# Will this change to a Trainium2 kernel pass its check?

The kernel runs 3 model parts in a row (f5, fnetb, gmlpl) on the 8 cores of one Trainium2 chip. It is written with Tile and Bass and kept as a source tree under src/, which a build step joins into one file. The check builds it, runs it in the instruction-level simulator with the race detector on, and compares the outputs with a reference. The source before the change passes.

## The change

~~~diff
--- a/src/f5/attention.py
+++ b/src/f5/attention.py
@@ -8,8 +8,8 @@
 def cols(g, q):
     return slice(256 * g + q, 256 * g + 256, 2)
 class Attention:
-    def __init__(self, env, q, k, v):
-        self.env, self.nc, self.q, self.k, self.v = env, env.nc, q, k, v
+    def __init__(self, env, q, k, v, values):
+        self.env, self.nc, self.q, self.k, self.v, self.values = env, env.nc, q, k, v, values
         self.neg, self.rec = env.sb("neg_m", [128, 12]), env.sb("rec", [128, 2, 2, 1], F32)
         self.p = [env.sb(f"p{h}", [128, 6, C.T]) for h in range(2)]
         self.out = {g.name: env.sb(f"mix_{g.name}", [128, g.slots, 128]) for g in (C.LATE, C.EARLY)}
@@ -51,7 +51,7 @@
             self.free[f"e{b}"] = self.weighed[unit] = s.mark("act", exp)
     def product(self, s, unit):
         (h, g), ps = UNITS[unit], self.o_ps[:, 0:260].rearrange("p (q h e) -> p q h e", q=2, h=2)
-        s.need("pe", self.weighed[unit], self.free.get("o"))
+        s.need("pe", self.weighed[unit], self.valued, self.free.get("o"))
         for j in range(2):
             for i in range(6):
                 mm = self.nc.tensor.matmul(ps[:, j, h, :], self.p[h][:, i, cols(g, j)], self.v[:, i, h, :], start=i == 0, stop=i == 5)
@@ -68,11 +68,12 @@
         slots = {1: self.out["late"][:, 0:2], 2: self.out["late"][:, 2:4], 0: self.out["early"][:, 0:2]}
         extras, used = extras
         tiles = [*self.q, *self.k, self.v, self.neg, self.rec, *self.p, *self.s_ps, *self.e_ps, self.m_ps, self.o_ps,
-                 "ident", "zeros", *used]
+                 "ident", "zeros", *self.values.tiles(), *used]
         with Section(self.env, "attention", tiles) as s:
             for j in range(2):
                 self.maximum(s, 0, j)
-            fill(self.env, 5, self.o_ps)
+            self.free["e0"], self.free["e1"] = self.values.finish(s, [e[:].rearrange("p a b -> p (a b)") for e in self.e_ps])
+            self.valued = self.free["e1"]
             self.append(s, 0)
             for j in range(2):
                 self.maximum(s, 1, j)
--- a/src/f5/config.py
+++ b/src/f5/config.py
@@ -19,7 +19,7 @@
 LATE, EARLY = Group("late", 1, 2), Group("early", 0, 1)
 WO = Blocks("wo", 8, D, 4, "f5_mod", "f5_out")
 WUP = Blocks("wup", 8, HID, 1, "f5_mod", "f5_early")
-WDOWN = Blocks("wdown", 16, D, 4, "f5_front", "f5_early")
+WDOWN = Blocks("wdown", 16, D, 4, ["f5_front", "f5_front", "f5_sent", "f5_sent"], "f5_early")
 WEIGHTS = [WO, WUP, WDOWN]
 BUFFERS = {"mod_rows": ([32, 512], F32), "mod_rest": ([32, 2, 512], F32), "got_late": ([128, 4, 128], BF), "got_early": ([128, 2, 128], BF),
            "y_late_all": ([128, 4, 768], BF)}
@@ -27,12 +27,12 @@
 PLAN = [
     ("condr", 256, "start", "f5_front"), ("cond_t", 512, "start", "f5_front"), ("cond_s", 512, "start", "f5_front"),
     ("cond_c", 32, "start", "f5_qkv"), ("bmod", 2048, "start", "f5_qkv"), ("mod_mine", 2048, "start", "f5_front"),
-    ("mod_mine_b", 4096, "f5_mod", "f5_qkv"), ("vT0", 768, "f5_qkv", "f5_qkv"), ("vT1", 768, "f5_qkv", "f5_qkv"), ("mod_rows", 2048, "start", "f5_qkv"), ("mod_rest", 4096, "start", "f5_ffn"),
+    ("mod_mine_b", 4096, "f5_mod", "f5_qkv"), ("vT0", 768, "f5_qkv", "f5_att"), ("vT1", 768, "f5_qkv", "f5_att"), ("mod_rows", 2048, "start", "f5_qkv"), ("mod_rest", 4096, "start", "f5_ffn"),
     ("mod_c", 64, "f5_mod", "f5_qkv"), ("mod1", 32, "f5_mod", "f5_qkv"), ("mod0", 32, "f5_mod", "f5_qkv"),
     ("mod_c2", 64, "f5_att", "f5_att"), ("mod_scale", 32, "f5_att", "f5_early"), ("mod_shift", 32, "f5_att", "f5_early"),
     ("x_st0", 64, "start", "f5_qkv"), ("x_st1", 64, "start", "f5_qkv"), ("x_mv0", 32, "start", "f5_qkv"), ("x_mv1", 32, "start", "f5_qkv"),
     ("xhat0", 2048, "x0", "f5_mod"), ("xhat1", 2048, "x0", "f5_mod"), ("xT0", 6144, "x0", "f5_att"), ("xT1", 6144, "x0", "f5_att"),
-    ("bqkv", 768, "start", "f5_qkv"), ("c_q", 32, "f5_mod", "f5_qkv"), ("c_k", 32, "f5_mod", "f5_qkv"), ("c_v", 32, "f5_mod", "f5_qkv"),
+    ("bqkv", 768, "start", "f5_qkv"), ("c_q", 32, "f5_mod", "f5_qkv"), ("c_k", 32, "f5_mod", "f5_qkv"), ("c_v", 32, "f5_mod", "f5_att"),
     ("cs", 768, "start", "f5_qkv"), ("csT", 1536, "f5_mod", "f5_qkv"), ("rope", 768, "f5_mod", "f5_qkv"),
     ("rope_f", 1536, "start", "f5_qkv"), ("cosT", 1536, "f5_mod", "f5_qkv"), ("sinT", 1536, "f5_mod", "f5_qkv"),
     ("rope_c0", 768, "f5_qkv", "f5_qkv"), ("rope_c1", 768, "f5_qkv", "f5_qkv"),
@@ -41,7 +41,7 @@
     ("k_a0", 1536, "x1", "f5_att"), ("k_a1", 1536, "x1", "f5_att"),
     ("v_a", 1568, "x1", "f5_att"), ("neg_m", 32, "f5_att", "f5_att"),
     ("p0", 9216, "f5_att", "f5_att"), ("p1", 9216, "f5_att", "f5_att"), ("rec", 64, "f5_att", "f5_att"),
-    ("y_late_all", 6144, "start", "f5_early"), ("y_late_end", 2048, "fn1_mix", "gm_in"), ("y_early_all", 4096, "fn1_mix", "gm_in"),
+    ("y_late_all", 6144, "start", "fn1_mix"), ("y_late_end", 2048, "fn1_mix", "gm_in"), ("y_early_all", 4096, "fn1_mix", "gm_in"),
 ]
 for _g, _b in ((LATE, "f5_ffn"), (EARLY, "f5_early")):
     _n, _w = _g.name, _g.W
--- a/src/f5/layer.py
+++ b/src/f5/layer.py
@@ -17,7 +17,7 @@
     own = ("f5_mod", "own_late", lambda env: block.load_rows(env, C.LATE))
     picks = ("f5_mod", "picks", lambda env: env.consts.load_picks(env))
     return [C.WUP.some("f5_w_up", (0, 1)), own, C.WUP.some("f5_w_up", (2, 3)), *rows[:8], C.WUP.some("f5_w_up", (4, 5)), picks,
-            *tables, C.WUP.some("f5_w_up", (6, 7)), *C.WDOWN.entries("f5_w_down"), *rows[8:]]
+            *tables, C.WUP.some("f5_w_up", (6, 7)), C.WDOWN.some("f5_w_down", (0, 1)), *rows[8:], C.WDOWN.some("f5_w_down", (2, 3))]
 def head(env, ex, heads):
     w = env.w
     q, k, v = heads
@@ -43,31 +43,28 @@
     g1, m0 = modulation.gain_and_shift(env, rows)
     rest = modulation.Rest(env, sc, w["wmod"], w["bmod"])
     wk = qkv.scale(env, "k", g1, 5)
-    ck = qkv.column(env, "k", w["bqkv"], m0, 0)
-    projection, values = qkv.Projection(env, xT, *tables), qkv.Values(env, xT, v)
+    ck = qkv.column(env, "k", w["bqkv"], m0, 1)
+    projection = qkv.Projection(env, xT, *tables)
     k0 = projection.begin(wk, 0, 384)
     next(stage)
     for name in ("f5_front", "f5_qkv"):
         env.enter(name)
     wv = qkv.scale(env, "v", g1, 8)
-    cv = qkv.column(env, "v", w["bqkv"], m0, 0)
-    values.project(wv, cv, 0)
+    values = qkv.Values(env, xT, v, wv, qkv.column(env, "v", w["bqkv"], m0, 1))
+    values.first(2)
     wq = qkv.scale(env, "q", g1, 5)
     k1 = projection.begin(wk, 384, 768)
     projection.end(k0, ck, k)
-    rest.take(env)
-    cq = qkv.column(env, "q", w["bqkv"], m0, 0)
+    cq = qkv.column(env, "q", w["bqkv"], m0, 1)
     q1 = projection.begin(wq, 256, 512)
     projection.end(k1, ck, k)
     q2 = projection.begin(wq, 512, 768)
     projection.end(q1, cq, q)
-    values.project(wv, cv, 1)
-    values.turn(0)
+    rest.take(env)
     q0 = projection.begin(wq, 0, 256)
     projection.end(q2, cq, q)
-    values.turn(1)
     projection.end(q0, cq, q)
-    return Attention(env, *heads), rest.send(env, ex)
+    return Attention(env, *heads, values), rest.send(env, ex)
 def run(env, ex):
     w = env.w
     heads = qkv.open_heads(env)
@@ -77,17 +74,19 @@
     side = modulation.Late(env, rest, C.LATE)
     mixed = attention.run(side.extras())
     columns = (side.scale, side.shift, side.scale, side.shift)
-    got = {name: ex.scatter(f"got_{name}", mixed[name][:]) for name in ("late", "early")}
+    got = {"late": ex.scatter("got_late", mixed["late"][:])}
+    env.stream.hold(ex.cc.last_trigger)
+    env.enter("f5_sent")
+    got["early"] = ex.scatter("got_early", mixed["early"][:])
     gates = {"late": [side.gate], "early": []}
     def spread(group, which, name, bank):
         gates[group.name].append(modulation.spread(env, rest, group, which, name, bank))
     warm(env, 7, 6)
-    late = block.run(env, C.LATE, got["late"], w["own_late"], gates["late"], columns, w, (0, 1, 2, 3, 3, 7), 3, 6,
-                     lambda: spread(C.LATE, 5, "gate_f", 5))
+    late = block.run(env, C.LATE, got["late"], w["own_late"], gates["late"], columns, w, (0, 1, 2, 3, 3, 7), 0, 6,
+                     lambda: (spread(C.LATE, 5, "gate_f", 5), next(early)))
     early = block.run(env, C.EARLY, got["early"], w["own_early"], gates["early"], columns, w, (4, 5, 6, 6, 6, 0), 4, 3)
     next(late)
     env.enter("f5_out")
-    next(early)
     next(late)
     next(late)
     env.enter("f5_norm")
--- a/src/f5/modulation.py
+++ b/src/f5/modulation.py
@@ -50,7 +50,7 @@
     return ex.gather("mod_rows", mine[0:128:32, :], "R j c -> S (R j) c")
 class Rest:
     def __init__(self, env, sc, w, b):
-        self.products = [Product(env, f"mod_ps_{i}", (4, 1)[i], which) for i, which in enumerate((ROWS, COLUMNS))]
+        self.products = [Product(env, f"mod_ps_{i}", (4, 0)[i], which) for i, which in enumerate((ROWS, COLUMNS))]
         for product in self.products:
             product.bias(b)
             product.weights(sc, w)
@@ -75,7 +75,7 @@
     return out[:].rearrange("p k (m h) -> p m h k", m=2)[:, m]
 def gain_and_shift(env, rows):
     nc, both = env.nc, env.fp("mod_c", [128, 4, 4])
-    columns(env, env.ps("mod_c_ps", 0, (128, 4, 32))[:], both, rows[:], turned=True)[1]()
+    columns(env, env.ps("mod_c_ps", 1, (128, 4, 32))[:], both, rows[:], turned=True)[1]()
     g1, m0 = env.fp("mod1", [128, 8]), env.sb("mod0", [128, 8])
     nc.vector.tensor_scalar(g1[:].rearrange("p (h k) -> p h k", h=2), vector(both, 1), 1.0, None, ALU.add)
     nc.vector.tensor_copy(m0[:].rearrange("p (h k) -> p h k", h=2), vector(both, 0))
--- a/src/f5/qkv.py
+++ b/src/f5/qkv.py
@@ -36,18 +36,27 @@
         for lo in (0, 384):
             env.nc.scalar.copy(k[h][64:65, lo:lo + 384], env.consts.ones[64:65, 0:384])
 class Values:
-    def __init__(self, env, xT, v):
-        self.env, self.xT, self.v, self.turned = env, xT, v, [env.sb(f"vT{u}", [128, 384]) for u in range(2)]
-    def project(self, w, col, u):
-        ps = self.env.ps(f"v_ps{u}", 2)
+    def __init__(self, env, xT, v, w, col):
+        self.env, self.xT, self.v, self.w, self.col = env, xT, v, w, col
+        self.turned = [env.sb(f"vT{u}", [128, 384]) for u in range(2)]
+    def project(self, ps, u):
         for k in range(8):
-            self.env.nc.tensor.matmul(ps[:, 0:384], w[:, k, :], self.xT[u][:, k, :], start=k == 0, stop=k == 7)
-        self.env.nc.scalar.activation(self.turned[u][:], ps[:, 0:384], ACT.Identity, bias=col[:])
-    def turn(self, u):
-        ps = self.env.ps(f"v_t{u}", 3 + u, (128, 3, 128), BF)
-        for i in range(3):
-            self.env.nc.tensor.transpose(ps[:, i, :], self.turned[u][:, 128 * i:128 * i + 128], self.env.consts.ident[:])
-        self.env.nc.vector.tensor_copy(self.v[:, 3 * u:3 * u + 3, :, 0:64], ps[:].rearrange("p i (h e) -> p i h e", h=2))
+            mm = self.env.nc.tensor.matmul(ps[:, 0:384], self.w[:, k, :], self.xT[u][:, k, :], start=k == 0, stop=k == 7)
+        return mm, lambda: self.env.nc.scalar.activation(self.turned[u][:], ps[:, 0:384], ACT.Identity, bias=self.col[:])
+    def first(self, bank):
+        self.project(self.env.ps("v_ps", bank), 0)[1]()
+    def tiles(self):
+        return [self.xT[1], self.v, self.w, self.col, *self.turned]
+    def finish(self, s, banks):
+        mm, take = self.project(banks[0], 1)
+        s.need("act", s.mark("pe", mm))
+        taken = s.mark("act", take())
+        s.need("pe", taken)
+        ps = banks[1].bitcast(BF)[:, 0:768].rearrange("p (i n) -> p i n", i=6)
+        for i in range(6):
+            mm = self.env.nc.tensor.transpose(ps[:, i, :], self.turned[i // 3][:, 128 * (i % 3):128 * (i % 3) + 128], self.env.consts.ident[:])
+        s.need("act", s.mark("pe", mm))
+        return taken, s.mark("act", self.env.nc.scalar.copy(self.v[:, :, :, 0:64], ps.rearrange("p i (h e) -> p i h e", h=2)))
 class Projection:
     def __init__(self, env, xT, cosT, sinT, rope):
         self.env, self.nc, self.xT, self.tables, self.rope, self.n = env, env.nc, xT, (cosT, sinT), rope, 0
--- a/src/fnetb/config.py
+++ b/src/fnetb/config.py
@@ -17,7 +17,7 @@
 FIRST_BUFFERS = {f"{name}{g}": GATHERED for g in (1, 0) for name in ("m0_all", "m0_got", "x1_all")}
 LAST_BUFFERS = {f"{name}{g}": GATHERED for g in (1, 0) for name in ("m1_all", "m1_got", "y1_all")}
 PLAN = [
-    ("ct_rows", 1024, "f5_mod", "f5_ffn"), ("st_rows", 1024, "f5_mod", "f5_ffn"), ("ct", 1024, "f5_out", "fn1_mix"), ("landed", 32, "fn0_mix", "fn0_mix"),
+    ("ct_rows", 1024, "f5_mod", "f5_ffn"), ("st_rows", 1024, "f5_mod", "f5_ffn"), ("ct", 1024, "f5_out", "fn1_mix"), ("landed", 32, "fn0_mix", "fn1_mix"),
     ("x_next", 1536, "fn0_ffn", "fn1_mix"),
 ]
 for _s, _m, _end in ((0, "fn0_mix", "f5_early"), (1, "fn1_mix", "gm_mix")):
--- a/src/fnetb/layer.py
+++ b/src/fnetb/layer.py
@@ -8,10 +8,12 @@
     *C.WUP[0].entries("fnetb_w_m0up"), *C.WDOWN[0].entries("fnetb_w_m0down"),
     *C.WUP[1].entries("fnetb_w_m1up"), *C.WDOWN[1].entries("fnetb_w_m1down"),
 ]
+def resume(env, tiles, stage):
+    landed = env.sb("landed", [1, 8])
+    env.stream.hold(env.nc.scalar.copy(landed[:], tiles[-1][0:1, 0, 0:8]))
+    env.enter(stage)
 def first(env, ex, every, tiles, own, meanwhile):
-    landed = env.sb("landed", [1, 8])
-    env.stream.hold(env.nc.scalar.copy(landed[:], tiles[0][0:1, 0, 0:8]))
-    env.enter("fn0_mix")
+    resume(env, tiles, "fn0_mix")
     x1 = mixing.run(env, 0, every, tiles, own)
     env.enter("fn0_ffn")
     env.x_next = env.sb("x_next", [64, C.D])
@@ -25,7 +27,7 @@
     meanwhile[1]()
     return lambda s: got[s // 2][:, s % 2, :], list(got.values()), env.x_next
 def last(env, ex, g, x1, banks):
-    return ffn.run(env, ex, 1, g, x1, banks, in_steps=g == 0, keep_warm=7 * g, before=2 * g, wait=3 * g)
+    return ffn.run(env, ex, 1, g, x1, banks, in_steps=g == 0, keep_warm=7 * g, before=2 * g, wait=7 * g)
 def end(stage):
     run_to_end(stage)
 def store_set(env, ex, g):
--- a/src/gmlpl/config.py
+++ b/src/gmlpl/config.py
@@ -7,7 +7,7 @@
 SHARDS = {"gmlpl_g_s0": (EIGHT,), "gmlpl_b_s0": (EIGHT,), "gmlpl_w_out0": (EIGHT, None)}
 WSIDE = Blocks("wside", 8, MINE, 8, "f5_out", "gm_in")
 WGATE = Blocks("wgate", 8, MINE, 8, "f5_out", "gm_in")
-WOUT = Blocks("wout", 3, D, 3, "fn0_mix", "gm_out")
+WOUT = Blocks("wout", 3, D, 3, "fn1_mix", "gm_out")
 WEIGHTS = [WSIDE, WGATE, WOUT]
 BUFFERS = {"h_all": ([128, 2, D], BF), "side_got": ([96, 128], F32), "gm_got": ([128, 2, D], BF), "y2_all": ([128, 2, D], BF)}
 PLAN = [
--- a/src/gmlpl/layer.py
+++ b/src/gmlpl/layer.py
@@ -4,7 +4,7 @@
 BIASES = {"bout": "gmlpl_b_out0"}
 NORM_ROWS = {"g_in": "gmlpl_g_a0", "b_in": "gmlpl_b_a0", "g_s": "gmlpl_g_s0", "b_s": "gmlpl_b_s0"}
 EARLY_LOADS = [("f5_mod", "gm_pos", tables.load_token_weights)]
-LOADS = [("f5_out", "gm_in", tables.input_weights), ("fn0_mix", "gm_out", tables.output_weights)]
+LOADS = [("f5_out", "gm_in", tables.input_weights), ("fn1_mix", "gm_out", tables.output_weights)]
 def run(env, ex, y1):
     w = env.w
     wside, bside, wgate, bgate = w["gm_in"]
--- a/src/schedule.py
+++ b/src/schedule.py
@@ -8,7 +8,7 @@
 from src.f5 import config as f5_config, layer as f5
 from src.fnetb import config as fnetb_config, layer as fnetb, mixing, tables as fnetb_tables
 from src.gmlpl import config as gmlpl_config, layer as gmlpl, tables as gmlpl_tables
-STAGES = ["start", "x0", "x1", "f5_mod", "f5_front", "f5_qkv", "f5_att", "f5_out", "f5_norm", "f5_ffn",
+STAGES = ["start", "x0", "x1", "f5_mod", "f5_front", "f5_qkv", "f5_att", "f5_sent", "f5_out", "f5_norm", "f5_ffn",
           "fn0_mix", "fn0_ffn", "f5_early", "fn1_mix", "fn1_ffn", "fn1_early", "gm_in", "gm_mix", "gm_out", "end"]
 LIMIT = 212800
 def run(tc, ins, outs):
@@ -26,13 +26,14 @@
                 env.consts = consts.Consts(env, lambda: env.enter("start"))
                 env.enter("x0")
                 every, late, early = f5.run(env, ex)
-                fillers = (lambda: (f5.store_late(env, every), next(early), fnetb_tables.affine(env, 0, "b", (2, 3)),
-                                    fnetb_tables.affine(env, 1, "a", (2, 3)), warm(env, 6)), lambda: env.enter("f5_early"))
+                fillers = (lambda: (next(early), fnetb_tables.affine(env, 0, "b", (2, 3)),
+                                    fnetb_tables.affine(env, 1, "a", (2, 3)), warm(env, 12)), lambda: env.enter("f5_early"))
                 x = fnetb.first(env, ex, lambda s: every[:, s, :], [every], late, fillers)
                 early = run_to_end(early)
-                warm(env, 5)
+                warm(env, 7)
             with round_of(env, {**f5_config.REST_BUFFERS, **fnetb_config.LAST_BUFFERS, **gmlpl_config.BUFFERS}) as ex:
-                env.enter("fn1_mix")
+                fnetb.resume(env, x[1], "fn1_mix")
+                f5.store_late(env, every)
                 tail(env, ex, mixing.run(env, 1, *x), late, early)
 def tail(env, ex, x1, late, early):
     env.enter("fn1_ffn")
~~~

## Review

The change moves the second value projection and the transposes into the attention section and shifts several tile lifetimes and stages. This opens the attention code: which engines use e_ps, o_ps and m_ps, and what do the dictionaries free and weighed order before the new finish step runs?

~~~text
$ cat -n src/f5/attention.py | sed -n '1,80p'
1	from concourse import mybir
2	from src.common.env import ACT, ALU, F32
3	from src.common.section import Section
4	from src.common.warm import fill
5	from src.f5 import config as C
6	UNITS = [(h, g) for g in (1, 2, 0) for h in range(2)]
7	BUSY = {4: 3, 5: 3, 6: 2}
8	def cols(g, q):
9	    return slice(256 * g + q, 256 * g + 256, 2)
10	class Attention:
11	    def __init__(self, env, q, k, v):
12	        self.env, self.nc, self.q, self.k, self.v = env, env.nc, q, k, v
13	        self.neg, self.rec = env.sb("neg_m", [128, 12]), env.sb("rec", [128, 2, 2, 1], F32)
14	        self.p = [env.sb(f"p{h}", [128, 6, C.T]) for h in range(2)]
15	        self.out = {g.name: env.sb(f"mix_{g.name}", [128, g.slots, 128]) for g in (C.LATE, C.EARLY)}
16	        self.s_ps = [env.ps(f"s_ps{i}", 2 * i, (128, 2, 512)) for i in range(2)]
17	        self.e_ps = [env.ps(f"e_ps{i}", 4 + i, (128, 2, 256)) for i in range(2)]
18	        self.m_ps, self.o_ps = env.ps("m_ps", 6, (1, 2, 128)), env.ps("o_ps", 7)
19	        self.free = {}
20	        self.maxed, self.rowed, self.weighed, self.multiplied = {}, {}, {}, {}
21	        self.exps = 0
22	    def maximum(self, s, unit, j):
23	        (h, g), ps = UNITS[unit], self.s_ps[j]
24	        s.need("pe", self.free.get(f"s{j}"))
25	        for u in range(2):
26	            mm = self.nc.tensor.matmul(ps[:, u, 0:384], self.q[h][:, cols(g, j)], self.k[h][:, 384 * u:384 * u + 384], start=True, stop=True)
27	        s.need("dve", s.mark("pe", mm))
28	        at = 2 * unit + j
29	        red = self.nc.vector.tensor_reduce(self.neg[:, at:at + 1], ps[:, :, 0:384], mybir.AxisListType.XY, ALU.max, negate=True)
30	        self.free[f"s{j}"] = self.maxed[unit, j] = s.mark("dve", red)
31	    def append(self, s, unit):
32	        h, g = UNITS[unit]
33	        s.need("pe", self.maxed[unit, 0], self.maxed[unit, 1], self.free.get("m"))
34	        for j in range(2):
35	            mm = self.nc.tensor.matmul(self.m_ps[:, j, :], self.neg[:, 2 * unit + j:2 * unit + j + 1], self.env.consts.ident[:], start=True, stop=True)
36	        s.need("act", s.mark("pe", mm))
37	        row = self.q[h][64:65, 256 * g:256 * g + 256].rearrange("a (p q) -> a q p", q=2)
38	        self.free["m"] = self.rowed[unit] = s.mark("act", self.nc.scalar.copy(row, self.m_ps[:]))
39	    def weights(self, s, unit, tiles):
40	        h, g = UNITS[unit]
41	        tokens = slice(256 * g, 256 * g + 256)
42	        for i in tiles:
43	            b = self.exps % 2
44	            self.exps += 1
45	            s.need("pe", self.rowed[unit], self.free.get(f"e{b}"))
46	            for j in range(2):
47	                r = slice(128 * (i + j), 128 * (i + j) + 128)
48	                mm = self.nc.tensor.matmul(self.e_ps[b][:, j, :], self.k[h][:, r], self.q[h][:, tokens], start=True, stop=True)
49	            s.need("act", s.mark("pe", mm))
50	            exp = self.nc.scalar.activation(self.p[h][:, i:i + 2, tokens], self.e_ps[b][:], ACT.Exp, scale=0.125)
51	            self.free[f"e{b}"] = self.weighed[unit] = s.mark("act", exp)
52	    def product(self, s, unit):
53	        (h, g), ps = UNITS[unit], self.o_ps[:, 0:260].rearrange("p (q h e) -> p q h e", q=2, h=2)
54	        s.need("pe", self.weighed[unit], self.free.get("o"))
55	        for j in range(2):
56	            for i in range(6):
57	                mm = self.nc.tensor.matmul(ps[:, j, h, :], self.p[h][:, i, cols(g, j)], self.v[:, i, h, :], start=i == 0, stop=i == 5)
58	        self.multiplied[unit] = s.mark("pe", mm)
59	    def finish(self, s, unit, out):
60	        ps = self.o_ps[:, 0:260].rearrange("p (q h e) -> p q h e", q=2, h=2)
61	        s.need("dve", self.multiplied[unit])
62	        s.need("dve", s.mark("dve", self.nc.vector.reciprocal(self.rec[:], ps[:, :, :, 64:65])))
63	        rec = self.rec[:].to_broadcast([128, 2, 2, 64])
64	        div = self.nc.vector.tensor_tensor(out.rearrange("p q (h e) -> p q h e", h=2), ps[:, :, :, 0:64], rec, ALU.mult)
65	        self.free["o"] = s.mark("dve", div)
66	        return self.free["o"]
67	    def run(self, extras):
68	        slots = {1: self.out["late"][:, 0:2], 2: self.out["late"][:, 2:4], 0: self.out["early"][:, 0:2]}
69	        extras, used = extras
70	        tiles = [*self.q, *self.k, self.v, self.neg, self.rec, *self.p, *self.s_ps, *self.e_ps, self.m_ps, self.o_ps,
71	                 "ident", "zeros", *used]
72	        with Section(self.env, "attention", tiles) as s:
73	            for j in range(2):
74	                self.maximum(s, 0, j)
75	            fill(self.env, 5, self.o_ps)
76	            self.append(s, 0)
77	            for j in range(2):
78	                self.maximum(s, 1, j)
79	            for unit in range(7):
80	                if unit < 6:
~~~

The attention lines show e_ps in banks 4 and 5, read by the scalar engine, and product reading v behind weighed and free["o"], with no need of its own for v; what the free entries order depends on Section. This asks how Section enters and leaves tiles, and what need and mark do.

~~~text
$ cat -n src/common/section.py | sed -n '1,80p'
1	from src.common.stream import Blocks, Row
2	SETS = 3
3	class Section:
4	    def __init__(self, env, name, tiles):
5	        self.env, self.nc, self.name, self.tiles = env, env.nc, name, []
6	        for tile in tiles:
7	            self.touch(tile)
8	        if not hasattr(env, "section_sems"):
9	            env.section_sems = [{e: env.tc.alloc_semaphore(f"sec{i}_{e}") for e in ("pe", "act", "dve")} for i in range(SETS)]
10	            env.sections = 0
11	        self.sems = env.section_sems[env.sections % SETS]
12	        env.sections += 1
13	        self.engines = {"pe": env.nc.tensor, "act": env.nc.scalar, "dve": env.nc.vector}
14	        self.marked = dict.fromkeys(self.sems, 0)
15	        self.seen = {e: dict.fromkeys(self.sems, 0) for e in self.sems}
16	        self.done = {}
17	    def __enter__(self):
18	        self.guard = self.env.tc.tile_critical(name=self.name, done=self.done)
19	        self.guard.__enter__()
20	        return self
21	    def __exit__(self, *error):
22	        for engine, n in self.marked.items():
23	            if n and not error[0]:
24	                self.done.setdefault((self.sems[engine], n), []).extend(t[:] for t in self.tiles)
25	        return self.guard.__exit__(*error)
26	    def touch(self, used):
27	        if isinstance(used, str):
28	            used = [getattr(self.env.consts, used)]
29	        elif isinstance(used, Row):
30	            used = [used.tile, self.env.consts.ones]
31	        elif isinstance(used, Blocks):
32	            used = used.tiles
33	        else:
34	            used = [used]
35	        self.tiles += [tile for tile in used if all(tile is not t for t in self.tiles)]
36	    def mark(self, engine, instruction):
37	        instruction.then_inc(self.sems[engine], 1)
38	        self.marked[engine] += 1
39	        return engine, self.marked[engine]
40	    def need(self, engine, *tokens):
41	        latest = {}
42	        for token in tokens:
43	            if token is not None:
44	                latest[token[0]] = max(latest.get(token[0], 0), token[1])
45	        for source, value in latest.items():
46	            if self.seen[engine][source] < value:
47	                self.engines[engine].wait_ge(self.sems[source], value)
48	                self.seen[engine][source] = value
49	    def last(self, engine):
50	        return engine, self.marked[engine]
51	    def ready(self, token, *tiles):
52	        tiles = [t for tile in tiles for t in (tile.tiles if isinstance(tile, Blocks) else [tile])]
53	        self.done.setdefault((self.sems[token[0]], token[1]), []).extend(t[:] for t in tiles)
~~~

Section shows that marks count per engine on three rotating semaphore sets and that tiles are released through done. This asks where the rest of src/common is defined, the placing of tiles included.

~~~text
$ grep -rnE 'tile_critical|def |^class |hold\(|last_trigger' src/common
src/common/warm.py:2:def warm(env, n, bank=BANK):
src/common/warm.py:5:def fill(env, n, ps):
src/common/section.py:3:class Section:
src/common/section.py:4:    def __init__(self, env, name, tiles):
src/common/section.py:17:    def __enter__(self):
src/common/section.py:18:        self.guard = self.env.tc.tile_critical(name=self.name, done=self.done)
src/common/section.py:21:    def __exit__(self, *error):
src/common/section.py:26:    def touch(self, used):
src/common/section.py:36:    def mark(self, engine, instruction):
src/common/section.py:40:    def need(self, engine, *tokens):
src/common/section.py:49:    def last(self, engine):
src/common/section.py:51:    def ready(self, token, *tiles):
src/common/cores.py:6:def own_rows(tile, dram, first, n_sets, pid, pieces=1):
src/common/arena.py:6:def haste(placed, at, size, a, b):
src/common/arena.py:13:def fit(plan, stages, order, limit):
src/common/arena.py:28:def solve(plan, stages, limit):
src/common/arena.py:39:def peaks(plan, stages):
src/common/arena.py:41:class Arena:
src/common/arena.py:42:    def __init__(self, sbuf, psum, plan, stages, limit):
src/common/arena.py:46:    def tile(self, name, shape, dtype):
src/common/arena.py:53:    def bank(self, name, first, shape=(128, 512), dtype=mybir.dt.float32):
src/common/split.py:6:class Split:
src/common/split.py:7:    def __init__(self, env, tag, n_blocks, banks):
src/common/split.py:10:    def open_banks(self, n=4):
src/common/split.py:13:    def bank(self, s):
src/common/split.py:19:    def turn(self, s, every):
src/common/split.py:33:    def inner(self, s, out, w, n_k, bias, tokens, which=range(3), busy=0):
src/common/split.py:47:    def partial(self, s, part, zT, w, width, tokens):
src/common/split.py:59:def block_in_steps(env, tag, every, wup, bup, wdown, width, banks):
src/common/split.py:70:def block(env, tag, every, wup, bup, wdown, width, banks):
src/common/split.py:79:def fold(env, ps, got, width, bias, extra):
src/common/stream.py:15:class Stream:
src/common/stream.py:16:    def __init__(self, env):
src/common/stream.py:20:    def load(self, tile, pieces, engine=None, run=None):
src/common/stream.py:27:        with self.env.tc.tile_critical(name=f"load{self.n}", done={(sem, 16 * len(pieces)): [tile[:]]}) as section:
src/common/stream.py:33:    def hold(self, ins):
src/common/stream.py:35:    def row(self, name, src):
src/common/stream.py:42:class Row:
src/common/stream.py:43:    def __init__(self, tile, view, ones):
src/common/stream.py:45:    def __call__(self, col, width):
(96 lines in all)
~~~

The grep located the arena in src/common/arena.py. This asks how the arena places tiles: is overlap of two live tiles refused, or only placed by plan, and what does bank check?

~~~text
$ cat -n src/common/arena.py | sed -n '1,70p'
1	import random
2	from concourse import mybir
3	ALIGN = 32
4	BANK = 2048
5	SEEDS = 60
6	def haste(placed, at, size, a, b):
7	    cost = 0
8	    for lo, hi, x, y in placed:
9	        if lo < at + size and at < hi:
10	            gap = a - y if y < a else x - b
11	            cost += {1: 8, 2: 3, 3: 1}.get(gap, 0)
12	    return cost
13	def fit(plan, stages, order, limit):
14	    placed, out, total = [], {}, 0
15	    for i in order:
16	        name, size, first, last = plan[i]
17	        a, b = stages.index(first), stages.index(last)
18	        size, at = -(-size // ALIGN) * ALIGN, 0
19	        for lo, hi, x, y in sorted(placed):
20	            if x <= b and a <= y and lo < at + size and at < hi:
21	                at = hi
22	        if at + size > limit:
23	            return None
24	        total += haste(placed, at, size, a, b)
25	        placed.append((at, at + size, a, b))
26	        out[name] = at
27	    return total, out
28	def solve(plan, stages, limit):
29	    assert len({e[0] for e in plan}) == len(plan), "two entries share a name"
30	    assert all(stages.index(a) <= stages.index(b) for _, _, a, b in plan), "an entry ends before it starts"
31	    fits = []
32	    for seed in range(SEEDS):
33	        rnd = random.Random(seed)
34	        weight = [e[1] * (1 + (0.5 * rnd.random() if seed else 0)) for e in plan]
35	        fits.append(fit(plan, stages, sorted(range(len(plan)), key=lambda i: -weight[i]), limit))
36	    fits = [f for f in fits if f]
37	    assert fits, f"no fit within {limit}; bytes per stage: {peaks(plan, stages)}"
38	    return min(fits, key=lambda f: f[0])[1]
39	def peaks(plan, stages):
40	    return {s: sum(size for _, size, a, b in plan if stages.index(a) <= i <= stages.index(b)) for i, s in enumerate(stages)}
41	class Arena:
42	    def __init__(self, sbuf, psum, plan, stages, limit):
43	        self.sbuf, self.psum = sbuf, psum
44	        self.offsets = solve(plan, stages, limit)
45	        self.sizes = {name: size for name, size, _, _ in plan}
46	    def tile(self, name, shape, dtype):
47	        words = 1
48	        for n in shape[1:]:
49	            words *= n
50	        size = words * mybir.dt.size(dtype)
51	        assert size <= self.sizes[name], f"{name}: {size} bytes, {self.sizes[name]} planned"
52	        return self.sbuf.tile(shape, dtype, name=name, offset=self.offsets[name])
53	    def bank(self, name, first, shape=(128, 512), dtype=mybir.dt.float32):
54	        return self.psum.tile(list(shape), dtype, name=name, offset=first * BANK)
~~~

The arena lines answer the question: placement is solved from the sizes and stages of the plan within a limit, so a tile used past its planned last stage may be overlaid. This asks in f5/layer.py which loads, generators and stages bound the steps that the change moves.

~~~text
$ cat -n src/f5/layer.py | sed -n '1,80p'
1	from src.common.order import run as run_to_end
2	from src.common.warm import warm
3	from src.fnetb import tables as fnetb_tables
4	from src.gmlpl import tables as gmlpl_tables
5	from src.f5.attention import Attention
6	from src.f5 import block, config as C, front, modulation, qkv, rope
7	BIASES = {"bo": "f5_b_o", "bup": "f5_b_up", "bdown": "f5_b_down"}
8	HEAD = [
9	    ("start", "cond", modulation.load), ("start", "x", lambda env: front.load(env, 0, 1)), ("start", "own_early", lambda env: block.load_rows(env, C.EARLY)),
10	    ("x0", "bmod", modulation.load_bias), ("x0", "rope", rope.load), ("x0", "m", lambda env: modulation.load_weights(env, 0)),
11	    ("x0", "x", lambda env: front.load(env, 2)), ("x0", "m", lambda env: modulation.load_weights(env, 1)),
12	    ("x0", "x", lambda env: front.load(env, 3, 4)), ("x0", "k", lambda env: qkv.load(env, "k")), ("x0", "x", lambda env: front.load(env, 5)),
13	    ("x1", "bqkv", qkv.load_bias), ("x1", "m", lambda env: modulation.load_weights(env, 2, 3, 4, 5)), ("x1", "v", lambda env: qkv.load(env, "v")),
14	    ("x1", "q", lambda env: qkv.load(env, "q")), *C.WO.entries("f5_w_o"),
15	]
16	def loads(rows, tables):
17	    own = ("f5_mod", "own_late", lambda env: block.load_rows(env, C.LATE))
18	    picks = ("f5_mod", "picks", lambda env: env.consts.load_picks(env))
19	    return [C.WUP.some("f5_w_up", (0, 1)), own, C.WUP.some("f5_w_up", (2, 3)), *rows[:8], C.WUP.some("f5_w_up", (4, 5)), picks,
20	            *tables, C.WUP.some("f5_w_up", (6, 7)), *C.WDOWN.entries("f5_w_down"), *rows[8:]]
21	def head(env, ex, heads):
22	    w = env.w
23	    q, k, v = heads
24	    qkv.fill(env, heads)
25	    xT = [env.sb(f"xT{u}", [128, 8, 384]) for u in range(2)]
26	    stage = front.run(env, xT)
27	    next(stage)
28	    sc = modulation.silu_column(env, w["cond"])
29	    product = modulation.Product(env, "mod_ps", 1, modulation.FIRST, turned=True)
30	    product.bias(w["bmod"])
31	    qkv.rows_of_ones(env, k)
32	    tables = rope.tables(env, *w["rope"])
33	    next(stage)
34	    mine = modulation.first(env, product, sc, w["wmod"])
35	    next(stage)
36	    rows = modulation.send(ex, mine)
37	    for name in ("x1", "f5_mod"):
38	        env.enter(name)
39	    for _ in range(3):
40	        warm(env, 4, 0)
41	        next(stage)
42	    warm(env, 6, 0)
43	    g1, m0 = modulation.gain_and_shift(env, rows)
44	    rest = modulation.Rest(env, sc, w["wmod"], w["bmod"])
45	    wk = qkv.scale(env, "k", g1, 5)
46	    ck = qkv.column(env, "k", w["bqkv"], m0, 0)
47	    projection, values = qkv.Projection(env, xT, *tables), qkv.Values(env, xT, v)
48	    k0 = projection.begin(wk, 0, 384)
49	    next(stage)
50	    for name in ("f5_front", "f5_qkv"):
51	        env.enter(name)
52	    wv = qkv.scale(env, "v", g1, 8)
53	    cv = qkv.column(env, "v", w["bqkv"], m0, 0)
54	    values.project(wv, cv, 0)
55	    wq = qkv.scale(env, "q", g1, 5)
56	    k1 = projection.begin(wk, 384, 768)
57	    projection.end(k0, ck, k)
58	    rest.take(env)
59	    cq = qkv.column(env, "q", w["bqkv"], m0, 0)
60	    q1 = projection.begin(wq, 256, 512)
61	    projection.end(k1, ck, k)
62	    q2 = projection.begin(wq, 512, 768)
63	    projection.end(q1, cq, q)
64	    values.project(wv, cv, 1)
65	    values.turn(0)
66	    q0 = projection.begin(wq, 0, 256)
67	    projection.end(q2, cq, q)
68	    values.turn(1)
69	    projection.end(q0, cq, q)
70	    return Attention(env, *heads), rest.send(env, ex)
71	def run(env, ex):
72	    w = env.w
73	    heads = qkv.open_heads(env)
74	    attention, rest = head(env, ex, heads)
75	    env.enter("f5_att")
76	    gmlpl_tables.mask(env, w["gm_pos"][0])
77	    side = modulation.Late(env, rest, C.LATE)
78	    mixed = attention.run(side.extras())
79	    columns = (side.scale, side.shift, side.scale, side.shift)
80	    got = {name: ex.scatter(f"got_{name}", mixed[name][:]) for name in ("late", "early")}
~~~

This asks in f5/config.py where w_v, wq, c_v, xT, WDOWN and y_late_all have their planned last stages.

~~~text
$ cat -n src/f5/config.py | sed -n '1,75p'
1	from src.common import ffn, norms
2	from src.common.cores import EIGHT
3	from src.common.env import BF, F32
4	from src.common.stream import Blocks
5	T, D, HID, HEADS, DH = 768, 1024, 2048, 2, 64
6	EPS = 1e-6
7	SHARDS = {
8	    "f5_cond": (None, EIGHT), "f5_w_mod": (EIGHT, None),
9	    "f5_w_q": (None, EIGHT), "f5_w_k": (None, EIGHT), "f5_w_v": (None, EIGHT),
10	    "f5_b_q": (EIGHT,), "f5_b_k": (EIGHT,), "f5_b_v": (EIGHT,),
11	}
12	class Group:
13	    def __init__(self, name, first, n_sets):
14	        self.name, self.first, self.n_sets = name, first, n_sets
15	        self.slots = 2 * n_sets
16	        self.rows = 32 * n_sets
17	        self.G = 128 // self.rows
18	        self.W = D // self.G
19	LATE, EARLY = Group("late", 1, 2), Group("early", 0, 1)
20	WO = Blocks("wo", 8, D, 4, "f5_mod", "f5_out")
21	WUP = Blocks("wup", 8, HID, 1, "f5_mod", "f5_early")
22	WDOWN = Blocks("wdown", 16, D, 4, "f5_front", "f5_early")
23	WEIGHTS = [WO, WUP, WDOWN]
24	BUFFERS = {"mod_rows": ([32, 512], F32), "mod_rest": ([32, 2, 512], F32), "got_late": ([128, 4, 128], BF), "got_early": ([128, 2, 128], BF),
25	           "y_late_all": ([128, 4, 768], BF)}
26	REST_BUFFERS = {"y_early_all": ([128, 2, 1024], BF), "y_late_end": ([128, 4, 256], BF)}
27	PLAN = [
28	    ("condr", 256, "start", "f5_front"), ("cond_t", 512, "start", "f5_front"), ("cond_s", 512, "start", "f5_front"),
29	    ("cond_c", 32, "start", "f5_qkv"), ("bmod", 2048, "start", "f5_qkv"), ("mod_mine", 2048, "start", "f5_front"),
30	    ("mod_mine_b", 4096, "f5_mod", "f5_qkv"), ("vT0", 768, "f5_qkv", "f5_qkv"), ("vT1", 768, "f5_qkv", "f5_qkv"), ("mod_rows", 2048, "start", "f5_qkv"), ("mod_rest", 4096, "start", "f5_ffn"),
31	    ("mod_c", 64, "f5_mod", "f5_qkv"), ("mod1", 32, "f5_mod", "f5_qkv"), ("mod0", 32, "f5_mod", "f5_qkv"),
32	    ("mod_c2", 64, "f5_att", "f5_att"), ("mod_scale", 32, "f5_att", "f5_early"), ("mod_shift", 32, "f5_att", "f5_early"),
33	    ("x_st0", 64, "start", "f5_qkv"), ("x_st1", 64, "start", "f5_qkv"), ("x_mv0", 32, "start", "f5_qkv"), ("x_mv1", 32, "start", "f5_qkv"),
34	    ("xhat0", 2048, "x0", "f5_mod"), ("xhat1", 2048, "x0", "f5_mod"), ("xT0", 6144, "x0", "f5_att"), ("xT1", 6144, "x0", "f5_att"),
35	    ("bqkv", 768, "start", "f5_qkv"), ("c_q", 32, "f5_mod", "f5_qkv"), ("c_k", 32, "f5_mod", "f5_qkv"), ("c_v", 32, "f5_mod", "f5_qkv"),
36	    ("cs", 768, "start", "f5_qkv"), ("csT", 1536, "f5_mod", "f5_qkv"), ("rope", 768, "f5_mod", "f5_qkv"),
37	    ("rope_f", 1536, "start", "f5_qkv"), ("cosT", 1536, "f5_mod", "f5_qkv"), ("sinT", 1536, "f5_mod", "f5_qkv"),
38	    ("rope_c0", 768, "f5_qkv", "f5_qkv"), ("rope_c1", 768, "f5_qkv", "f5_qkv"),
39	    ("rope_s0", 768, "f5_qkv", "f5_qkv"), ("rope_s1", 768, "f5_qkv", "f5_qkv"),
40	    ("q_a0", 1536, "x1", "f5_att"), ("q_a1", 1536, "x1", "f5_att"),
41	    ("k_a0", 1536, "x1", "f5_att"), ("k_a1", 1536, "x1", "f5_att"),
42	    ("v_a", 1568, "x1", "f5_att"), ("neg_m", 32, "f5_att", "f5_att"),
43	    ("p0", 9216, "f5_att", "f5_att"), ("p1", 9216, "f5_att", "f5_att"), ("rec", 64, "f5_att", "f5_att"),
44	    ("y_late_all", 6144, "start", "f5_early"), ("y_late_end", 2048, "fn1_mix", "gm_in"), ("y_early_all", 4096, "fn1_mix", "gm_in"),
45	]
46	for _g, _b in ((LATE, "f5_ffn"), (EARLY, "f5_early")):
47	    _n, _w = _g.name, _g.W
48	    PLAN += [(f"gate_a_{_n}", 4 * _w, "f5_att", _b), (f"gate_f_{_n}", 4 * _w, "f5_att", _b), (f"x_{_n}", 2 * _w, "f5_mod" if _g is LATE else "start", _b),
49	             (f"mix_{_n}", 256 * _g.slots, "f5_att", "f5_out"), (f"got_{_n}", 256 * _g.slots, "start", "f5_out"),
50	             (f"mixT_{_n}", 16 * _g.rows, "f5_out", "f5_out"), (f"tmp_{_n}", 4 * _w, "f5_out", _b),
51	             (f"x1_{_n}", 4 * _w, "f5_out", _b), (f"h_{_n}", 2 * _w, "f5_out", _b),
52	             (f"y_{_n}", 2048, "f5_ffn", "gm_in")]
53	    PLAN += norms.plan(f"ln_{_n}", _g.G, "f5_out", _b) + ffn.plan(_n, _w, 2 * _w, "f5_out", _b)
54	PLAN += [(f"x{_i}", 2048, "start" if _i < 2 else "x0", "f5_mod") for _i in range(6)]
55	PLAN += [(f"wmod{_m}", 2048, "start" if _m < 2 else "x0", "f5_mod" if _m < 2 else "f5_qkv") for _m in range(6)]
56	PLAN += [(f"w{_n}", 2048, "x0", "f5_qkv") for _n in "kqv"] + [(f"w{_n}_m", 2048, "f5_qkv", "f5_att") for _n in "kqv"]
57	for _w in WEIGHTS:
58	    PLAN += _w.plan()
~~~

config.py plans wv_m and xT1 through f5_att, v_a too. This asks which banks and tiles qkv.scale, qkv.column and Projection use, since mod_ps_1 moves to bank 0 and is now taken after q1 and q2 begin.

~~~text
$ cat -n src/f5/qkv.py | sed -n '1,80p'
1	from src.common.env import ACT, ALU, BF
2	from src.common.stream import SHORT
3	from src.f5 import config as C
4	def load(env, name):
5	    w = env.w[f"w{name}"] = env.sb(f"w{name}", [128, 8, 128])
6	    env.stream.load(w, [(w[:].rearrange("p k n -> p (k n)"), env.ins[f"f5_w_{name}"].rearrange("(p k) n -> p (k n)", k=8))], run=SHORT if name == "k" else None)
7	def load_bias(env):
8	    b = env.sb("bqkv", [1, 384])
9	    env.stream.load(b, [(b[0:1, 128 * i:128 * i + 128], env.ins[f"f5_b_{name}"].rearrange("(a n) -> a n", a=1)) for i, name in enumerate("qkv")], env.nc.scalar)
10	    return b
11	def scale(env, name, g1, on_dve):
12	    w, out = env.w[f"w{name}"], env.sb(f"w{name}_m", [128, 8, 128])
13	    for k in range(8):
14	        if k < on_dve:
15	            env.nc.vector.tensor_scalar(out[:, k, :], w[:, k, :], g1[:, k:k + 1], None, ALU.mult)
16	        else:
17	            env.nc.scalar.activation(out[:, k, :], w[:, k, :], ACT.Copy, scale=g1[:, k:k + 1])
18	    return out
19	def column(env, name, b, m0, bank):
20	    nc, at, ps, col = env.nc, 128 * "qkv".index(name), env.ps(f"c_ps_{name}", bank, (128, 1)), env.fp(f"c_{name}", [128, 1])
21	    nc.tensor.matmul(ps[:], b[0:1, at:at + 128], env.consts.ones[0:1, 0:1], start=True, stop=False)
22	    for k in range(8):
23	        nc.tensor.matmul(ps[:], env.w[f"w{name}"][:, k, :], m0[:, k:k + 1], start=False, stop=k == 7)
24	    nc.scalar.copy(col[:], ps[:])
25	    return col
26	def open_heads(env):
27	    q, k = [[env.sb(f"{name}_a{h}", [128, C.T]) for h in range(2)] for name in "qk"]
28	    return q, k, env.sb("v_a", [128, 6, 2, 65])
29	def fill(env, heads):
30	    q, k, v = heads
31	    env.nc.vector.memset(v[:, :, :, 64:65], 1.0)
32	    for tile in (*k, *q):
33	        env.nc.gpsimd.memset(tile[64:128, :], 0.0)
34	def rows_of_ones(env, k):
35	    for h in range(2):
36	        for lo in (0, 384):
37	            env.nc.scalar.copy(k[h][64:65, lo:lo + 384], env.consts.ones[64:65, 0:384])
38	class Values:
39	    def __init__(self, env, xT, v):
40	        self.env, self.xT, self.v, self.turned = env, xT, v, [env.sb(f"vT{u}", [128, 384]) for u in range(2)]
41	    def project(self, w, col, u):
42	        ps = self.env.ps(f"v_ps{u}", 2)
43	        for k in range(8):
44	            self.env.nc.tensor.matmul(ps[:, 0:384], w[:, k, :], self.xT[u][:, k, :], start=k == 0, stop=k == 7)
45	        self.env.nc.scalar.activation(self.turned[u][:], ps[:, 0:384], ACT.Identity, bias=col[:])
46	    def turn(self, u):
47	        ps = self.env.ps(f"v_t{u}", 3 + u, (128, 3, 128), BF)
48	        for i in range(3):
49	            self.env.nc.tensor.transpose(ps[:, i, :], self.turned[u][:, 128 * i:128 * i + 128], self.env.consts.ident[:])
50	        self.env.nc.vector.tensor_copy(self.v[:, 3 * u:3 * u + 3, :, 0:64], ps[:].rearrange("p i (h e) -> p i h e", h=2))
51	class Projection:
52	    def __init__(self, env, xT, cosT, sinT, rope):
53	        self.env, self.nc, self.xT, self.tables, self.rope, self.n = env, env.nc, xT, (cosT, sinT), rope, 0
54	    def begin(self, w, lo, hi):
55	        i, self.n = self.n % 2, self.n + 1
56	        nc, ps, at = self.nc, self.env.ps(f"qk_ps{i}", 5 + i), lo
57	        while at < hi:
58	            u, first = divmod(at, 384)
59	            size = min(384 - first, hi - at)
60	            for k in range(8):
61	                nc.tensor.matmul(ps[:, at - lo:at - lo + size], w[:, k, :], self.xT[u][:, k, first:first + size], start=k == 0, stop=k == 7)
62	            at += size
63	        return i, ps, lo, hi
64	    def end(self, begun, col, heads):
65	        i, ps, lo, hi = begun
66	        nc, n, out = self.nc, hi - lo, self.env.ps(f"rot_ps{i}", (7, 1)[i])
67	        parts = [self.env.sb(f"rope_{name}{i}", [128, 384]) for name in "cs"]
68	        for part, table in zip(parts, self.tables):
69	            nc.vector.scalar_tensor_tensor(part[:, 0:n], ps[:, 0:n], col[:], table[:, lo:hi], ALU.add, ALU.mult)
70	        nc.tensor.matmul(out[:, 0:n], self.env.consts.ident[:], parts[0][:, 0:n], start=True, stop=False)
71	        nc.tensor.matmul(out[:, 0:n], self.rope[:, 0:128], parts[1][:, 0:n], start=False, stop=True)
72	        for h in range(2):
73	            nc.scalar.copy(heads[h][0:64, lo:hi], out[64 * h:64 * h + 64, 0:n])
~~~

This asks which bank tiles modulation.Rest writes and when take reads them.

~~~text
$ cat -n src/f5/modulation.py | sed -n '1,80p'
1	from concourse import mybir
2	from src.common.env import ACT, ALU, BF
3	FIRST, COLUMNS, ROWS = (0, 1), (3, 4), (2, 5)
4	def load(env):
5	    cond = env.sb("condr", [1, 128])
6	    env.stream.load(cond, [(cond[:], env.ins["f5_cond"][:, :])], env.nc.scalar)
7	    return cond
8	def load_bias(env):
9	    b = env.sb("bmod", [6, 1024])
10	    env.stream.load(b, [(b[:], env.ins["f5_b_mod"].rearrange("(m n) -> m n", m=6))], env.nc.scalar)
11	    return b
12	def load_weights(env, *vectors):
13	    for m in vectors:
14	        w = env.w.setdefault("wmod", {})[m] = env.sb(f"wmod{m}", [128, 1024])
15	        env.stream.load(w, [(w[:], env.ins["f5_w_mod"][:, 1024 * m:1024 * m + 1024])])
16	def silu_column(env, cond):
17	    nc, k = env.nc, env.consts
18	    t, s = env.fp("cond_t", [1, 128]), env.fp("cond_s", [1, 128])
19	    nc.scalar.activation(t[:], cond[:], ACT.Tanh, scale=0.5)
20	    k.cast(env)
21	    nc.vector.scalar_tensor_tensor(s[:], t[:], 1.0, cond[:], ALU.add, ALU.mult)
22	    turned = env.ps("mod_t", 0, (128, 1))
23	    nc.tensor.transpose(turned[:], s[:], k.ident_f[0:1, 0:1])
24	    sc = env.sb("cond_c", [128, 1])
25	    nc.scalar.mul(sc[:], turned[:], 0.5)
26	    return sc
27	def cut(tile, half, turned):
28	    if turned:
29	        return tile.rearrange("q (p h k) -> q h p k", p=128, h=2)[:, half]
30	    return tile[:, 512 * half:512 * half + 512]
31	class Product:
32	    def __init__(self, env, name, bank, which, turned=False):
33	        self.nc, self.which, self.turned = env.nc, which, turned
34	        self.ps, self.eighth = env.ps(name, bank), env.consts.eighth
35	    def add(self, left, right, start):
36	        for j in range(4):
37	            out = self.ps[32 * j:32 * j + 32, :]
38	            out = out.rearrange("q (p k) -> q p k", k=4) if self.turned else out
39	            self.nc.tensor.matmul(out, left(self.which[j // 2]), cut(right(j // 2), j % 2, self.turned), start=start, stop=not start)
40	    def bias(self, b):
41	        self.add(lambda m: self.eighth[:, m:m + 1].to_broadcast([6, 32]), lambda i: b[:], True)
42	    def weights(self, sc, w):
43	        self.add(lambda m: sc[:].to_broadcast([128, 32]), lambda i: w[self.which[i]][:], False)
44	def first(env, product, sc, w):
45	    product.weights(sc, w)
46	    mine = env.fp("mod_mine", [128, 512])
47	    env.nc.scalar.copy(mine[:], product.ps[:])
48	    return mine
49	def send(ex, mine):
50	    return ex.gather("mod_rows", mine[0:128:32, :], "R j c -> S (R j) c")
51	class Rest:
52	    def __init__(self, env, sc, w, b):
53	        self.products = [Product(env, f"mod_ps_{i}", (4, 1)[i], which) for i, which in enumerate((ROWS, COLUMNS))]
54	        for product in self.products:
55	            product.bias(b)
56	            product.weights(sc, w)
57	    def take(self, env):
58	        self.mine = env.fp("mod_mine_b", [128, 2, 512])
59	        high, low = pair(self.mine)
60	        env.nc.scalar.copy(high, self.products[0].ps[:])
61	        env.nc.scalar.copy(self.mine[:, 0, :], self.products[1].ps[:])
62	        env.nc.vector.tensor_tensor(low, self.products[0].ps[:], high, ALU.subtract)
63	    def send(self, env, ex):
64	        return ex.gather("mod_rest", self.mine[0:128:32, :, :], "R j b c -> S (R j) b c")
65	def pair(tile):
66	    both = tile[:, 1, :].bitcast(BF)
67	    return both[:, 0:512], both[:, 512:1024]
68	def columns(env, ps, out, rows, turned=False):
69	    nc = env.nc
70	    for k in range(4):
71	        block = rows[:, k:512:4] if turned else rows[:, 128 * k:128 * k + 128]
72	        mm = nc.tensor.transpose(ps[:, k, :], block, env.consts.ident_f[0:32, 0:32])
73	    return mm, lambda: nc.vector.tensor_reduce(out[:], ps.rearrange("p k (r j) -> p k j r", j=4), mybir.AxisListType.X, ALU.add)
74	def vector(out, m):
75	    return out[:].rearrange("p k (m h) -> p m h k", m=2)[:, m]
76	def gain_and_shift(env, rows):
77	    nc, both = env.nc, env.fp("mod_c", [128, 4, 4])
78	    columns(env, env.ps("mod_c_ps", 0, (128, 4, 32))[:], both, rows[:], turned=True)[1]()
79	    g1, m0 = env.fp("mod1", [128, 8]), env.sb("mod0", [128, 8])
80	    nc.vector.tensor_scalar(g1[:].rearrange("p (h k) -> p h k", h=2), vector(both, 1), 1.0, None, ALU.add)
~~~

mod_ps_1 in bank 0 now lives until take after q1 and q2; Projection uses banks 5, 6, 7 and 1, columns bank 1 and v_ps bank 2. front.py is still unseen. This asks which banks front.run uses in the step after Rest opens mod_ps_1 in bank 0, and when it reads xhat.

~~~text
$ cat -n src/f5/front.py | sed -n '1,70p'
1	from src.common import norms
2	from src.common.env import ALU, BF
3	from src.common.stream import SHORT
4	from src.f5 import config as C
5	def load(env, *tiles):
6	    for i in tiles:
7	        x = env.w.setdefault("x_tiles", {})[i] = env.sb(f"x{i}", [128, C.D])
8	        env.stream.load(x, [(x[:], env.ins["f5_x"][128 * i:128 * i + 128, :])], env.nc.scalar if i < 2 else None, SHORT if i >= 3 else None)
9	def statistics(env, i):
10	    nc, x = env.nc, env.w["x_tiles"][i]
11	    st = env.fp(f"x_st{i % 2}", [128, 2, 6])
12	    for u in range(2):
13	        nc.vector.bn_stats(st[:, u, :], x[:, 512 * u:512 * u + 512])
14	    mv = env.fp(f"x_mv{i % 2}", [128, 2])
15	    nc.vector.bn_aggr(mv[:], st[:].rearrange("p a b -> p (a b)"))
16	    norms.rstd(env, mv[:, 1:2], mv[:, 1:2], C.EPS)
17	    return mv
18	def turn(env, i, mv, xT):
19	    nc = env.nc
20	    xhat = env.sb(f"xhat{i % 2}", [128, C.D])
21	    nc.vector.tensor_scalar(xhat[:], env.w["x_tiles"][i][:], mv[:, 0:1], mv[:, 1:2], ALU.subtract, ALU.mult)
22	    ps = env.ps("x_t", 2 + i % 2, (128, 8, 128), BF)
23	    for k in range(8):
24	        nc.tensor.transpose(ps[:, k, :], xhat[:, k:C.D:8], env.consts.ident[:])
25	    at = 128 * (i % 3)
26	    nc.scalar.copy(xT[i // 3][:, :, at:at + 128], ps[:])
27	def run(env, xT):
28	    mv = statistics(env, 0)
29	    yield
30	    for i in range(6):
31	        ahead = statistics(env, i + 1) if i < 5 else None
32	        turn(env, i, mv, xT)
33	        mv = ahead
34	        yield
~~~

front.py uses banks 2 and 3, so mod_ps_1 in bank 0 meets no user in the lines read. This asks where block.run calls the lambda that now also advances early, and which banks late and early hold at that point.

~~~text
$ cat -n src/f5/block.py | sed -n '1,80p'
1	from src.common import ffn, norms, packed
2	from src.common.cores import own_rows
3	from src.common.env import ACT, ALU, BF, F32
4	from src.common.warm import warm
5	from src.f5 import config as C
6	def load_rows(env, group):
7	    x = env.sb(f"x_{group.name}", [128, group.W])
8	    env.stream.load(x, own_rows(x, env.ins["f5_x"], group.first, group.n_sets, env.pid, group.G))
9	    return x
10	def turned_mix(env, group, got, banks):
11	    nc = env.nc
12	    mixT = env.sb(f"mixT_{group.name}", [128, 8, group.rows])
13	    for g in range(group.n_sets):
14	        ps = env.ps(f"got_ps{g}_{group.name}", banks[g], (128, 2, 128), BF)
15	        for q in range(2):
16	            landed = nc.tensor.transpose(ps[:, q, :], got[:, 2 * g + q, :], env.consts.ident[:])
17	        out = mixT[:, :, 32 * g:32 * g + 32].rearrange("e r (p q) -> e q r p", q=2)
18	        (nc.scalar.copy if g or group is C.EARLY else nc.vector.tensor_copy)(out, ps[:].rearrange("e q (r p) -> e q r p", r=8))
19	    return mixT, landed
20	def modulated(nc, group, scale, shift):
21	    n, nb = group.rows, group.W // 128
22	    def take(engine, j, out, turned):
23	        for g in range(group.G):
24	            kt, at = nb * g + j, slice(n * g, n * g + n)
25	            if engine == "act":
26	                last = nc.scalar.activation(out[:, at], turned[:, at], ACT.Identity, bias=shift[:, kt:kt + 1], scale=scale[:, kt:kt + 1])
27	            else:
28	                last = nc.vector.tensor_scalar(out[:, at], turned[:, at], scale[:, kt:kt + 1], shift[:, kt:kt + 1], ALU.mult, ALU.add)
29	        return last
30	    return take
31	def run(env, group, got, x, gates, columns, w, banks, keep_warm, busy, meanwhile=lambda: None):
32	    nc, n, W, name = env.nc, group.rows, group.W, group.name
33	    mixT, landed = turned_mix(env, group, got, banks)
34	    if group is C.LATE:
35	        env.stream.hold(landed)
36	    ps = env.ps(f"o_ps_{name}", banks[2])
37	    packed.rows_by_weight(nc, ps, group.G, W, W, lambda k: mixT[:, k, :], w["wo"], 8, w["bo"])
38	    yield
39	    tmp, x1 = env.fp(f"tmp_{name}", [128, W]), env.fp(f"x1_{name}", [128, W])
40	    nc.vector.tensor_tensor(tmp[:], ps[:, 0:W], gates[0][:], ALU.mult)
41	    nc.vector.tensor_tensor(x1[:], tmp[:], x[:], ALU.add)
42	    yield
43	    warm(env, 2 if group is C.LATE else 0)
44	    norm = norms.Norm(env, f"ln_{name}", group.G, C.EPS, banks[0], keep_warm)
45	    norm.measure(x1[:])
46	    meanwhile()
47	    norm.root()
48	    h = env.sb(f"h_{name}", [128, W])
49	    norm.center(h[:], x1[:])
50	    yield
51	    core, uses = ffn.Ffn(env, name, group.G, W, 2 * W, banks), columns[2:]
52	    weights = (w["wup"], w["bup"], 8, w["wdown"], w["bdown"], 16)
53	    if group is C.LATE:
54	        core.run(h, *weights, take=modulated(nc, group, *columns[:2]), uses=uses, warm=2, busy=busy)
55	    else:
56	        yield from core.run_in_two(h, *weights, modulated(nc, group, *columns[:2]), uses, busy)
57	    ps = core.down_ps
58	    yield
59	    nc.vector.tensor_tensor(tmp[:], ps[:, 0:W], gates[1][:], ALU.mult)
60	    y = env.sb(f"y_{name}", [n, 1024])
61	    for lo, hi in ((0, 512), (512, 768), (768, 1024)):
62	        for g in range(lo // W, -(-hi // W)):
63	            a, b = max(lo, W * g), min(hi, W * g + W)
64	            at, c = slice(n * g, n * g + n), slice(a - W * g, b - W * g)
65	            nc.vector.tensor_tensor(y[:, a:b], tmp[at, c], x1[at, c], ALU.add)
66	        if lo == 512:
67	            yield y
68	    return y
69	def store(env, group, every, first, width):
70	    for g in range(group.n_sets):
71	        lo = 256 * (group.first + g)
72	        rows = env.outs[0][lo:lo + 256, first:first + width].rearrange("(p q) c -> p q c", q=2)
73	        env.nc.sync.dma_start(rows, every[:, 2 * g:2 * g + 2, 0:width])
~~~

block.py runs the lambda inside late's third step. This asks from which stage the second round's buffers are planned, as store_late now runs after they open.

~~~text
$ cat -n src/fnetb/config.py | sed -n '1,50p'
1	from src.common import norms
2	from src.common.cores import EIGHT
3	from src.common.env import BF
4	from src.common.stream import Blocks
5	T, D, HID, MINE = 512, 768, 3072, 384
6	EPS = 1e-6
7	ROWS, G, W = 64, 2, 384
8	SHARDS = {}
9	for _s in range(2):
10	    SHARDS |= {f"fnetb_w_m{_s}up": (None, EIGHT), f"fnetb_b_m{_s}up": (EIGHT,), f"fnetb_w_m{_s}down": (EIGHT, None)}
11	COS_D = Blocks("cd", 6, D, 3, "f5_out", "fn1_mix")
12	SIN_D = Blocks("sd", 6, D, 3, "f5_out", "fn1_mix")
13	WUP = [Blocks(f"wup{s}", 6, MINE, 6, ("f5_out", "fn0_mix")[s], ("f5_early", "gm_mix")[s]) for s in range(2)]
14	WDOWN = [Blocks(f"wdown{s}", 3, D, 3, ("f5_out", "fn0_mix")[s], ("f5_early", "gm_mix")[s]) for s in range(2)]
15	WEIGHTS = [COS_D, SIN_D, *WUP, *WDOWN]
16	GATHERED = [128, 2, D], BF
17	FIRST_BUFFERS = {f"{name}{g}": GATHERED for g in (1, 0) for name in ("m0_all", "m0_got", "x1_all")}
18	LAST_BUFFERS = {f"{name}{g}": GATHERED for g in (1, 0) for name in ("m1_all", "m1_got", "y1_all")}
19	PLAN = [
20	    ("ct_rows", 1024, "f5_mod", "f5_ffn"), ("st_rows", 1024, "f5_mod", "f5_ffn"), ("ct", 1024, "f5_out", "fn1_mix"), ("landed", 32, "fn0_mix", "fn0_mix"),
21	    ("x_next", 1536, "fn0_ffn", "fn1_mix"),
22	]
23	for _s, _m, _end in ((0, "fn0_mix", "f5_early"), (1, "fn1_mix", "gm_mix")):
24	    PLAN += [(f"uT{_s}", 1536, _m, _m), (f"fn_tmp{_s}", 1536, _m, _m), (f"m_rows{_s}", 1536, _m, _end), (f"m_out{_s}", 768, _m, _m)] + norms.plan(f"ln_a{_s}", G, _m, _m)
25	    PLAN += [(f"{_k}_a{_s}", 768, ("f5_ffn", "fn0_ffn")[_s], _m) for _k in "gb"] + [(f"{_k}_b{_s}", 384, ("fn0_ffn", "fn1_ffn")[_s], _end) for _k in "gb"]
26	    for _g in (1, 0):
27	        _a, _b = (("fn0_ffn", "f5_early"), ("fn1_ffn", "gm_mix" if _g == 0 else "fn1_ffn"))[_s]
28	        _first = "start" if _s == 0 else "fn1_mix"
29	        _t = f"fn{_s}{_g}"
30	        PLAN += [(f"m{_s}_all{_g}", 3072, _first, _b), (f"m{_s}_got{_g}", 3072, _first, _b), (f"{_t}_xT", 3072, _a, _b),
31	                 (f"{_t}_hidT", 1536, _a, _b), (f"{_t}_part", 3072, _a, _b), (f"{_t}_tmp", 768, _a, _b)]
32	        PLAN += norms.plan(f"ln_b{_s}{_g}", 4, _a, _b)
33	for _g in range(2):
34	    PLAN += [(f"x1_all{_g}", 3072, "start", "fn1_mix"), (f"fn0{_g}_out", 384, "fn0_ffn", "f5_early"), (f"fn1{_g}_out", 384, "fn1_ffn", "end"), (f"y1_rows{_g}", 1536, "fn1_ffn", "end"), (f"y1_all{_g}", 3072, "fn1_mix", "end")]
35	for _w in WEIGHTS:
36	    PLAN += _w.plan()
~~~

This asks which first stages gmlpl/config.py plans for h_all, side_got, gm_got and y2_all, all opened when the second round is entered.

~~~text
$ cat -n src/gmlpl/config.py | sed -n '1,50p'
1	from src.common import norms
2	from src.common.cores import EIGHT
3	from src.common.env import BF, F32
4	from src.common.stream import Blocks
5	T, D, WIDE, MINE = 256, 1024, 3072, 384
6	EPS = 1e-5
7	SHARDS = {"gmlpl_g_s0": (EIGHT,), "gmlpl_b_s0": (EIGHT,), "gmlpl_w_out0": (EIGHT, None)}
8	WSIDE = Blocks("wside", 8, MINE, 8, "f5_out", "gm_in")
9	WGATE = Blocks("wgate", 8, MINE, 8, "f5_out", "gm_in")
10	WOUT = Blocks("wout", 3, D, 3, "fn0_mix", "gm_out")
11	WEIGHTS = [WSIDE, WGATE, WOUT]
12	BUFFERS = {"h_all": ([128, 2, D], BF), "side_got": ([96, 128], F32), "gm_got": ([128, 2, D], BF), "y2_all": ([128, 2, D], BF)}
13	PLAN = [
14	    ("wpos", 1024, "f5_mod", "gm_mix"), ("wposT", 1024, "f5_ffn", "gm_mix"), ("bpos", 512, "f5_mod", "gm_mix"),
15	    ("g_in", 512, "fn1_ffn", "gm_in"), ("b_in", 512, "fn1_ffn", "gm_in"), ("g_s", 768, "fn1_ffn", "gm_mix"),
16	    ("b_s", 768, "fn1_ffn", "gm_mix"), ("in_tmp", 1024, "fn1_ffn", "gm_in"), ("h_out", 512, "fn1_ffn", "gm_in"), ("h_rows", 2048, "fn1_ffn", "gm_in"),
17	    ("h_all", 4096, "fn1_mix", "gm_in"), ("gm_xT", 4096, "gm_in", "gm_in"), ("side", 1536, "gm_in", "gm_mix"),
18	    ("side_st", 64, "gm_in", "gm_mix"), ("side_row", 512, "gm_in", "gm_mix"), ("side_got", 512, "fn1_mix", "gm_mix"),
19	    ("side_ev", 384, "gm_in", "gm_mix"), ("side_mv", 32, "gm_in", "gm_mix"), ("side_rs", 32, "gm_in", "gm_mix"), ("side_tmp", 1536, "gm_mix", "gm_mix"),
20	    ("side_n", 1536, "gm_mix", "gm_mix"), ("gateT", 1536, "gm_in", "gm_mix"), ("zT", 1536, "gm_mix", "gm_out"),
21	    ("gm_part", 4096, "gm_out", "gm_out"), ("gm_got", 4096, "fn1_mix", "gm_out"), ("y2", 2048, "gm_out", "gm_out"),
22	    ("y2_all", 4096, "fn1_mix", "end"),
23	] + norms.plan("ln_in", 4, "fn1_ffn", "gm_in")
24	for _w in WEIGHTS:
25	    PLAN += _w.plan()
~~~

Both config files plan every second-round buffer printed there from fn1_mix, so y_late_all, kept through fn1_mix, shares no bytes with them. Still open: the solved offsets, and tile_critical's entry rules. Does the check on the changed kernel confirm that it passes?

## Verdict

1. The change moves the second value projection and the transposes into the attention section, WDOWN.2 and WDOWN.3 to f5_sent, early's first step into late's third, and store_late and WOUT to fn1_mix.
2. Values: Tile ordered turned and v before. Now act waits for the PE mark, PE for taken, act for the transposes; product needs valued. weights takes free e0 and e1 before reusing banks 4 and 5.
3. Lifetimes: xT1, wv_m, v_a and the new vT and c_v all last through f5_att. values.tiles() lists xT1, v, w, col and both vT tiles, not xT0, which finish does not read.
4. Banks: mod_ps_1 waits in bank 0 until take. In between, front uses bank 3, Projection 5, 6, 7 and 1, columns 1, v_ps 2. Early's step uses 4 and 6, beside the norm in 0 and the gate in 5.
5. Second round: its buffers start at fn1_mix, y_late_all and landed last through it, so the arena separates them.
6. The risk that weighs most is a lost wait on v or PSUM; step 2 closes it. Open: the solver's new offsets (wk_m is written before front's last turn uses x5 and xhat1) and section entry waits, likely harmless.

Forecast: passes.

## The check

~~~text
tile_stack_f5_fnetb_gmlpl.py: 34 modules, 1619 lines
Relative error of output 0 in the simulator: 2.405e-03
Relative error of output 1 in the simulator: 4.554e-03
Relative error of output 2 in the simulator: 5.985e-03
1 passed
~~~

## What the pass rests on

The check confirmed the forecast: it passed with relative errors of 2.405e-03, 4.554e-03 and 5.985e-03. Inside the section Section.need makes an engine wait for marks, and finish has one such need that holds PE until act has written vT1. Does the check fail when that wait alone is taken away?

In Values.finish in src/f5/qkv.py, act writes vT1 from bank 4, and PE then transposes vT0 and vT1 into bank 5. The line that makes PE need taken orders the transposes of vT1 behind that write. The later need of free e0 by weights comes after the transposes in PE's order, so it does not protect them. Without the line, PE can likely reach vT1 while act is still waiting for the projection or writing its result, so the transposes should read bytes that are not yet written.

~~~diff
--- a/src/f5/qkv.py
+++ b/src/f5/qkv.py
@@ -51,7 +51,6 @@
         mm, take = self.project(banks[0], 1)
         s.need("act", s.mark("pe", mm))
         taken = s.mark("act", take())
-        s.need("pe", taken)
         ps = banks[1].bitcast(BF)[:, 0:768].rearrange("p (i n) -> p i n", i=6)
         for i in range(6):
             mm = self.env.nc.tensor.transpose(ps[:, i, :], self.turned[i // 3][:, 128 * (i % 3):128 * (i % 3) + 128], self.env.consts.ident[:])
~~~

The build likely succeeds and the run fails on vT1: the race detector reports a RaceCondition between the act write and the PE transposes.

~~~text
tile_stack_f5_fnetb_gmlpl.py: 34 modules, 1618 lines
E   concourse.bass_interp.WorkerRaceCondition: Worker process crashed during simulation: 1 (exit code 1), 2 (exit code 1), 3 (exit code 1), 4 (exit code 1), 5 (exit code 1), 6 (exit code 1), 7 (exit code 1), 8 (exit code 1)
E   Worker 1 raised bass_rust.RaceCondition: Single-core race (core 0)
E   WRITE(vT1_652) without proper synchronization with prior op READ(vT1_652) which is PE instruction #419, but this WRITE is only synchronized with PE instructions through #415.
E   Prior Instruction I-820 :  PE Matmult out=[dt.bfloat16@e_ps1_786_set+384:[[1024, 128], [1, 128]]] in=[dt.bfloat16@ident_155_set:[[128, 128], [1, 128]], dt.bfloat16@vT1_652_set:[[384, 128], [1, 128]]] start_tensor_calc=True stop_tensor_calc=True is_transpose=True tile_size=(128, 128) tile_position=(0, 0)  layer=timed_kernel
E   Current Instruction I-816 : ACT Activation wait:S[sec0_pe]>=3 out=[dt.bfloat16@vT1_652_set:[[384, 128], [1, 384]]] in=[dt.float32@e_ps0_785_set:[[512, 128], [1, 384]], dt.float32@c_v_640_set:[[1, 128], [1, 1]], 1, 0] func=ActivationFunctionType.Identity  update:S[sec0_act]++1 layer=timed_kernel
E   Prior READ AP: PhysicalAccessPattern(ap=[[384, 128], [1, 128]], offset=0, dtype=dt.bfloat16, dynamic_ap_info=None, memref='vT1_652', memsetref='vT1_652_set', shape_register=None, bass_ap=None)
E   Current WRITE AP: PhysicalAccessPattern(ap=[[384, 128], [1, 384]], offset=0, dtype=dt.bfloat16, dynamic_ap_info=None, memref='vT1_652', memsetref='vT1_652_set', shape_register=None, bass_ap=None)
E   Shadow view of prior READ:451
E   Shadow view of current WRITE:459
E   Prior Instruction Traceback:
E     File "test_sim_stack_f5_fnetb_gmlpl.py", line 1161, in test_tile_stack_f5_fnetb_gmlpl
E       _rtest()
E     File "test_sim_stack_f5_fnetb_gmlpl.py", line 867, in test_tile_stack_f5_fnetb_gmlpl
E       _ret = tile_stack_f5_fnetb_gmlpl_kernel(tc, ins, outs)
E     File "src/main.py:8, in tile_stack_f5_fnetb_gmlpl_kernel
E       schedule__run(tc, ins, outs)
E     File "src/schedule.py:28, in schedule__run
E       every, late, early = f5_layer__run(env, ex)
E     File "src/f5/layer.py:75, in f5_layer__run
E       mixed = attention.run(side.extras())
E     File "src/f5/attention.py:75, in run
E       self.free["e0"], self.free["e1"] = self.values.finish(s, [e[:].rearrange("p a b -> p (a b)") for e in self.e_ps])
E     File "src/f5/qkv.py:56, in finish
E       mm = self.env.nc.tensor.transpose(ps[:, i, :], self.turned[i // 3][:, 128 * (i % 3):128 * (i % 3) + 128], self.env.consts.ident[:])
E   Current Instruction Traceback:
E     File "test_sim_stack_f5_fnetb_gmlpl.py", line 1161, in test_tile_stack_f5_fnetb_gmlpl
E       _rtest()
E     File "test_sim_stack_f5_fnetb_gmlpl.py", line 867, in test_tile_stack_f5_fnetb_gmlpl
E       _ret = tile_stack_f5_fnetb_gmlpl_kernel(tc, ins, outs)
E     File "src/main.py:8, in tile_stack_f5_fnetb_gmlpl_kernel
E       schedule__run(tc, ins, outs)
E     File "src/schedule.py:28, in schedule__run
E       every, late, early = f5_layer__run(env, ex)
E     File "src/f5/layer.py:75, in f5_layer__run
E       mixed = attention.run(side.extras())
E     File "src/f5/attention.py:75, in run
E       self.free["e0"], self.free["e1"] = self.values.finish(s, [e[:].rearrange("p a b -> p (a b)") for e in self.e_ps])
E     File "src/f5/qkv.py:53, in finish
E       taken = s.mark("act", take())
E     File "src/f5/qkv.py:45, in <lambda>
E       return mm, lambda: self.env.nc.scalar.activation(self.turned[u][:], ps[:, 0:384], common_env__ACT.Identity, bias=self.col[:])
E   caused by RuntimeError: in instruction I-816: OpDebugInfo(OpDebugInfoData { op_name: None, tensorizer_id: None, filename: Some("tile_stack_f5_fnetb_gmlpl.py"), lineno: Some(1039), bass_funcname: Some("f5_qkv__Values.project.<locals>.<lambda>"), kernel_name: Some("test_tile_stack_f5_fnetb_gmlpl:timed_kernel"), 
E   (The other workers' errors are in this exception's `raised`, and on stderr.)
1 failed
~~~

## Why

In the changed kernel, Values.finish in src/f5/qkv.py runs inside the attention section: act writes vT1 from e_ps0, and PE transposes vT0 and vT1 into e_ps1. The line s.need("pe", taken) puts these transposes behind act's mark. With it the check passed. With that line alone removed, worker 1 raised RaceCondition: act's write of vT1, waiting for sec0_pe at 3, was synchronized with PE only through #415, while the transpose that had read vT1 was #419. The runs do not isolate the other needs of finish, the bank moves, the new stages, the hold on the late scatter or the later store_late.

In both versions that passed, a need on act's mark stood between act's write of p and PE's product; in the changed kernel another stood before PE's transposes of vT1, and without it the check failed.

Read before the verdict: src/f5/attention.py:1-80, src/common/section.py:1-80, src/common/arena.py:1-70, src/f5/layer.py:1-80, src/f5/config.py:1-75, src/f5/qkv.py:1-80, src/f5/modulation.py:1-80, src/f5/front.py:1-70, src/f5/block.py:1-80, src/fnetb/config.py:1-50, src/gmlpl/config.py:1-50.
